# Will this change to a Trainium2 kernel pass its check?

The kernel runs 3 model parts in a row (fnetb, mingru, cerebras) on the 8 cores of one Trainium2 chip. It is written with Tile and Bass and kept as a source tree under src/, which a build step joins into one file. The check builds it, runs it in the instruction-level simulator with the race detector on, and compares the outputs with a reference. The source before the change passes.

## The change

~~~diff
--- a/src/mingru/carry.py
+++ b/src/mingru/carry.py
@@ -1,5 +1,4 @@
 from concourse import bass, mybir
-from src.common import ring
 from src.common.tick import wait
 A = mybir.AluOpType
 def in_order(core, tile, width):
@@ -11,54 +10,48 @@
     first, second = in_order(c, c.mem["last"], 12)
     two = lambda ap: ap.rearrange("p (k f) -> p k f", k=2)
     wait(V, c.dve, v)
-    v = c.dve.by(V.tensor_tensor(two(step[:]), two(first), second[:, 0:6].unsqueeze(1).broadcast_to([128, 2, 6]), op=A.mult))
+    v = c.dve.by(V.tensor_tensor(two(step[:]), two(first), second[:, 6:12].unsqueeze(1).broadcast_to([128, 2, 6]), op=A.mult))
     wait(V, c.dve, v)
-    v = c.dve.by(V.tensor_tensor(step[:, 6:12], step[:, 6:12], second[:, 6:12], op=A.add))
+    v = c.dve.by(V.tensor_tensor(step[:, 0:6], step[:, 0:6], second[:, 0:6], op=A.add))
     c.holds(c.dve, step, c.mem["last"])
     return v
 def exchange(core, v):
-    c, mem = core, core.mem
-    bank = ring.take(c, 7)
+    c, mem, bank = core, core.mem, core.bank[0]
     wait(c.PE, c.dve, v)
     w = c.pe.by(c.PE.transpose(bank[0:12, 0:128], mem["step"][:], mem["ident32"][:]))
     wait(c.DVE, c.pe, w)
     v = c.dve.by(c.DVE.tensor_copy(mem["step_t"][:], bank[0:12, 0:128]))
-    ring.done(c, 7, c.dve)
+    c.cleared = c.dve.by(c.DVE.memset(mem["joined"][:], 0.0))
     wait(c.POOL, c.dve, v)
     c.links.gather(c.links.ends, mem["steps_t"][:], mem["step_t"][:])
     c.holds(c.pe, *c.names("step", "ident32"), bank)
     c.holds(c.dve, mem["step_t"])
     c.holds(c.pool, mem["step_t"])
 def receive(core):
-    c, mem = core, core.mem
-    bank = ring.take(c, 7)
+    c, mem, bank = core, core.mem, core.bank[0]
+    wait(c.PE, c.dve, c.cleared)
     wait(c.PE, *c.links.ends.now)
     for r in range(8):
         ins = c.PE.transpose(bank[:, 12 * r : 12 * r + 12], mem["steps_t"][:, r, :], mem["ident32"][0:12, 0:12])
     c.holds(c.pe, mem["steps_t"], mem["ident32"], bank)
     return c.pe.by(ins)
 def combine(core, received):
-    c, V, out = core, core.DVE, core.mem["carries"]
-    steps = c.bank[7][:, 0:96].rearrange("p (r k) -> p r k", r=8)
-    both = lambda g, at: steps[:, 2 * g : 2 * g + 2, at : at + 6]
-    slot = lambda g: out[:, g, :].rearrange("p (h c) -> p h c", h=2)
-    V.memset(out[:, 0, :], 0.0)
+    c, V, out, joined = core, core.DVE, core.mem["carries"], core.mem["joined"]
+    steps = c.bank[0][:, 0:96].rearrange("p (g h k) -> p h k g", g=4, h=2)
     wait(V, c.pe, received)
-    v = c.dve.by(V.tensor_copy(slot(1), both(0, 6)))
-    for g in (1, 2):
-        wait(V, c.dve, v)
-        v = c.dve.by(V.tensor_tensor(slot(g + 1), slot(g), both(g, 0), op=A.mult))
-        wait(V, c.dve, v)
-        v = c.dve.by(V.tensor_tensor(slot(g + 1), slot(g + 1), both(g, 6), op=A.add))
-    ring.done(c, 7, c.dve)
+    for k in (0, 1):
+        to = joined[:, k, :].rearrange("p (h f g) -> p h f g", h=2, g=5)[:, :, :, 1:5]
+        v = c.dve.by(V.tensor_copy(to, steps[:, :, 6 * k : 6 * k + 6]))
     wait(V, c.dve, v)
-    entering = out[:].rearrange("p g c -> p (g c)")[:, bass.ds(c.rank * 6, 6)]
+    v = c.dve.by(V.tensor_tensor_scan(out[:], joined[:, 1, :], joined[:, 0, :], 0.0, op0=A.mult, op1=A.add))
+    wait(V, c.dve, v)
+    entering = out[:, bass.ds(c.rank % 2 * 30 + c.rank // 2, 6, step=5)]
     first, second = in_order(c, c.mem["carry"], 6)
     ends, _ = in_order(c, c.mem["last"], 12)
     V.tensor_copy(first, entering)
-    v = c.dve.by(V.tensor_tensor(second, entering, ends[:, 0:6], op=A.mult))
+    v = c.dve.by(V.tensor_tensor(second, entering, ends[:, 6:12], op=A.mult))
     wait(V, c.dve, v)
-    v = c.dve.by(V.tensor_tensor(second, second, ends[:, 6:12], op=A.add))
-    c.holds(c.dve, out, *c.names("carry", "last"))
+    v = c.dve.by(V.tensor_tensor(second, second, ends[:, 0:6], op=A.add))
+    c.holds(c.dve, out, joined, *c.names("carry", "last"), c.bank[0])
     return v
 
--- a/src/mingru/gates.py
+++ b/src/mingru/gates.py
@@ -22,14 +22,18 @@
         for j in range(4):
             ins = project(c, bank[:, 128 * j : 128 * j + 128], weight(c, "gu" if j % 2 else "gf", 2 * n + j // 2), xt, slot)
         wait(c.ACT, c.pe, c.pe.by(ins))
-        wait(c.DVE, c.act, opened(c, bank, n))
+        opens, fed = opened(c, bank, n), []
+        of = lambda t, j: mem[t][:, 2 * (c.pairs % 2) + j, :]
         for j in (0, 1):
-            decay, drop, feed = (mem[t][:, 2 * (c.pairs % 2) + j, :] for t in ("decay", "drop", "feed"))
-            f, u = 2 * n + j, bank[:, 256 * j + 128 : 256 * j + 256]
-            fed = c.dve.by(c.DVE.scalar_tensor_tensor(feed, u, c.columns.col(U_BIAS, f), drop, op0=A.add, op1=A.mult))
-            if j:
-                ring.done(c, 5 + n, c.dve)
-            c.scanned[c.pairs % 2] = scan.local(c, slot, f, decay, feed, fed)
+            wait(c.DVE, c.act, opens[j])
+            scan.products(c, slot, 2 * n + j, of("decay", j))
+        wait(c.DVE, c.act, opens[2])
+        for j in (0, 1):
+            u, bias = bank[:, 256 * j + 128 : 256 * j + 256], c.columns.col(U_BIAS, 2 * n + j)
+            fed.append(c.dve.by(c.DVE.scalar_tensor_tensor(of("feed", j), u, bias, of("drop", j), op0=A.add, op1=A.mult)))
+        ring.done(c, 5 + n, c.dve)
+        for j in (0, 1):
+            c.scanned[c.pairs % 2] = scan.states(c, slot, 2 * n + j, of("decay", j), of("feed", j), fed[j])
         c.pairs += 1
     if slot:
         c.stream.free(*(f"g{n}{k}" for n in "fu" for k in range(3)))
@@ -39,9 +43,12 @@
 def opened(core, bank, n):
     c, mem, bias = core, core.mem, core.mem["forget_bias"]
     wait(c.ACT, c.dve, c.scanned[c.pairs % 2])
-    for j in (0, 1):
-        f, at, piece = 2 * n + j, 2 * (c.pairs % 2) + j, bank[:, 256 * j : 256 * j + 128]
-        c.ACT.activation(mem["decay"][:, at, :], piece, SIGMOID, bias=bias[:, f : f + 1], scale=1.0)
-        a = c.act.by(c.ACT.activation(mem["drop"][:, at, :], piece, SIGMOID, bias=bias[:, 6 + f : 7 + f], scale=-1.0))
-    return a
+    counts = []
+    for name, sign, first in (("decay", 1.0, 0), ("drop", -1.0, 6)):
+        for j in (0, 1):
+            f, at, piece = 2 * n + j, 2 * (c.pairs % 2) + j, bank[:, 256 * j : 256 * j + 128]
+            ins = c.ACT.activation(mem[name][:, at, :], piece, SIGMOID, bias=bias[:, first + f : first + f + 1], scale=sign)
+            if first == 0 or j:
+                counts.append(c.act.by(ins))
+    return counts
 
--- a/src/mingru/plan.py
+++ b/src/mingru/plan.py
@@ -5,8 +5,9 @@
     "decay": ("values", LATER + 12288, (128, 4, 128), F32), "drop": ("values", LATER + 14336, (128, 4, 128), F32),
     "feed": ("values", LATER + 16384, (128, 4, 128), F32), "side": ("values", LATER + 18432, (128, 6, 256), BF),
     "last": ("values", LATER + 22528, (128, 2, 12), F32),
-    "step": ("values", LATER + 22624, (128, 12), F32), "carries": ("values", LATER + 23072, (128, 4, 12), F32),
-    "carry": ("values", LATER + 23264, (128, 2, 6), F32), "step_t": ("act", 35680, (12, 128), F32), "steps_t": ("act", 31584, (12, 8, 128), F32), "opened": ("act", 3072, (128, 2, 256), BF),
+    "step": ("values", LATER + 22624, (128, 12), F32), "carries": ("values", LATER + 23072, (128, 60), F32),
+    "carry": ("values", LATER + 23328, (128, 2, 6), F32), "joined": ("values", LATER + 23392, (128, 2, 60), F32),
+    "step_t": ("act", 35680, (12, 128), F32), "steps_t": ("act", 31584, (12, 8, 128), F32), "opened": ("act", 3072, (128, 2, 256), BF),
     "forget_bias": ("const", 5376, (128, 12), F32), "out_bias": ("const", 3840, (1, 768), BF),
 }
 def pairs(ins, name):
--- a/src/mingru/scan.py
+++ b/src/mingru/scan.py
@@ -1,17 +1,19 @@
 from concourse import mybir
 from src.common.tick import wait
 A = mybir.AluOpType
-def local(core, slot, f, decay, feed, fed):
-    c, V, mem, at = core, core.DVE, core.mem, slice(128 * slot, 128 * slot + 128)
-    V.tensor_tensor_scan(mem["product"][:, f, at], decay, decay, 1.0, op0=A.mult, op1=A.bypass)
+def products(core, slot, f, decay):
+    out = core.mem["product"][:, f, 128 * slot : 128 * slot + 128]
+    core.DVE.tensor_tensor_scan(out, decay, decay, 1.0, op0=A.mult, op1=A.bypass)
+def states(core, slot, f, decay, feed, fed):
+    c, V, out = core, core.DVE, core.mem["state"][:, f, 128 * slot : 128 * slot + 128]
     wait(V, c.dve, fed)
-    return c.dve.by(V.tensor_tensor_scan(mem["state"][:, f, at], decay, feed, 0.0, op0=A.mult, op1=A.add))
+    return c.dve.by(V.tensor_tensor_scan(out, decay, feed, 0.0, op0=A.mult, op1=A.add))
 def ends(core):
     c, V, mem = core, core.DVE, core.mem
     at_end = lambda t: mem[t][:].rearrange("p f (s t) -> p s f t", s=2)[:, :, :, 127]
     wait(V, *c.dve.now)
-    V.tensor_copy(mem["last"][:, :, 0:6], at_end("product"))
-    v = c.dve.by(V.tensor_copy(mem["last"][:, :, 6:12], at_end("state")))
+    V.tensor_copy(mem["last"][:, :, 6:12], at_end("product"))
+    v = c.dve.by(V.tensor_copy(mem["last"][:, :, 0:6], at_end("state")))
     c.holds(c.dve, *c.names("product", "state", "last"))
     return v
 
~~~

## Review

The change moves the carry exchange from bank 7 behind a ring to bank 0 and enlarges the carries tile. Which lines of src/ name bank[0], ring or place LATER?

~~~text
$ grep -rnE 'bank\[|ring\.|LATER|\.bank|carry\.|scan\.|cleared' src
src/schedule.py:95:    joined = carry.join(c, scan.ends(c))
src/schedule.py:97:    carry.exchange(c, joined)
src/schedule.py:101:    counts = trail.trail(c, carry.combine(c, carry.receive(c)), prepared)
src/common/sums.py:8:            ins = c.PE.matmul(c.bank[2 * s + h][:, 0:384], lhsT=lhsT, rhs=rhs(h), start=i == 0, stop=i == len(terms) - 1)
src/common/sums.py:10:    c.holds(c.pe, c.bank[2 * s], c.bank[2 * s + 1])
src/common/sums.py:15:    a = c.act.by(c.ACT.copy(out[:, 0:384], c.bank[2 * s][:, 0:384]))
src/common/sums.py:17:    d = c.dve.by(c.DVE.tensor_copy(out[:, 384:768], c.bank[2 * s + 1][:, 0:384]))
src/common/sums.py:18:    c.holds(c.act, out, c.bank[2 * s])
src/common/sums.py:19:    c.holds(c.dve, out, c.bank[2 * s + 1])
src/common/sums.py:34:        ins = c.PE.matmul(c.bank[h][:, 0:384], lhsT=c.mem["ident"][:], rhs=came[:, 384 * h : 384 * h + 384], start=False, stop=True, skip_group_check=True)
src/common/sums.py:36:    c.holds(c.pe, came, c.mem["ident"], c.bank[0], c.bank[1])
src/common/flip.py:19:            ins = c.PE.matmul(c.bank[h][:, 128 * i : 128 * i + 128], lhsT=rows[:, at : at + 128], rhs=ident[:], start=True, stop=True)
src/common/flip.py:27:            ins = gained(c, h, xt[:, 0, j, :], c.bank[h][:, 128 * i : 128 * i + 128], c.columns.col(gain, j), c.columns.col(bias, j) if bias else None)
src/common/flip.py:29:        c.holds(tick, xt, c.bank[h], c.mem["cols"])
src/common/norm.py:7:    return [core.bank[h][:, 0:384] for h in (0, 1)]
src/common/arena.py:9:        self.banks = [nc.alloc_psum_tensor(f"bank{i}", [128, 512], F32) for i in range(8)]
src/common/core.py:15:        self.bank = self.mem.banks
src/common/columns.py:29:        bank = ring.take(c, 7)
src/common/columns.py:31:        v = c.pe.by(c.PE.matmul(bank[:, 0:n], lhsT=vecs[0:n, :], rhs=mem["ident"][0:n, 0:n], start=True, stop=True))
src/common/columns.py:33:        c.dve.by(c.DVE.tensor_copy(mem["cols"][:, start : start + n], bank[:, 0:n]))
src/common/columns.py:34:        ring.done(c, 7, c.dve)
src/common/ring.py:4:    return core.bank[i]
src/common/ring.py:7:    core.holds(tick, core.bank[i])
src/common/ready.py:3:    ident, out = core.mem["ident"][:], ring.take(core, i)[:, 0:128]
src/fnetb/down.py:9:        out, columns = c.bank[2 * s + h][:, 0:384], slice(384 * h, 384 * h + 384)
src/fnetb/down.py:19:    c.holds(c.pe, mem["hidden"], c.bank[2 * s], c.bank[2 * s + 1])
src/fnetb/tokens.py:10:        ins = c.PE.matmul(c.bank[4 + j][:], lhsT=lhsT, rhs=mem["angles"][:, k, :], start=k == 0, stop=k == 7)
src/fnetb/tokens.py:16:        bank = c.bank[4 + j]
src/fnetb/tokens.py:19:            c.DVE.tensor_copy(out[:, j, 0:256], bank[:, 0:256])
src/fnetb/tokens.py:20:            c.dve.by(c.DVE.tensor_scalar(out[:, j, 256:512], bank[:, 256:512], -1.0, None, op0=mybir.AluOpType.mult))
src/fnetb/tokens.py:23:            c.ACT.copy(out[:, j, 0:256], bank[:, 0:256])
src/fnetb/tokens.py:24:            c.act.by(c.ACT.activation(out[:, j, 256:512], bank[:, 256:512], COPY, scale=-1.0))
src/fnetb/tokens.py:28:    c.holds(c.pe, *c.names("x_cols", "angles"), *c.bank[0:7])
src/fnetb/angles.py:3:    c, mem, bank = core, core.mem, core.bank[k % 4]
src/fnetb/angles.py:9:        ins = c.PE.matmul(bank[:, 128 * i : 128 * i + 128], lhsT=t, rhs=mem["ident"][:], start=True, stop=True)
src/fnetb/angles.py:13:        c.turned.append((c.act, c.act.by(c.ACT.copy(mem["angles"][:, k, :], bank[:]))))
src/fnetb/angles.py:16:        c.turned.append((c.dve, c.dve.by(c.DVE.tensor_copy(mem["angles"][:, k, :], bank[:]))))
src/fnetb/tables.py:29:            bank, at = c.bank[2 * i + h], slice(384 * h, 384 * h + 384)
src/fnetb/tables.py:30:            v = c.pe.by(c.PE.matmul(bank[:, 0:384], lhsT=mem["ones"][:], rhs=mem[f"{name}_row"][:, at], start=True, stop=True))
src/fnetb/tables.py:32:            c.dve.by(c.DVE.tensor_copy(mem[f"{name}_rows"][:, at], bank[:, 0:384]))
(139 lines in all)
~~~

The listing showed schedule.py lines 95 to 101 calling the carry functions, with bank[0] also used by sums.py, flip.py and norm.py; the LATER placement was cut off. What runs before, between and after these calls in schedule.py?

~~~text
$ cat -n src/schedule.py | sed -n '50,125p'
50	    c.columns.build(0)
51	    preload(c, F.Gelu_apprx_tanh)
52	    summed = sums.receive(c, 0)
53	    c.stream.pump()
54	    xt = c.mem["xt0"]
55	    ready = turn_over(c, 0, summed, fnetb.EPS, True, xt, fnetb.GAIN, fnetb.BIAS, idle=16)
56	    hid = up.up(c, xt, ready, lambda: (tables.spread_rows(c), prepare.build(c)))
57	    c.stream.pump()
58	    sums.send(c, 1, down.product(c, 1, xt, hid[1]))
59	    c.columns.build(1)
60	    gates.biases(c)
61	    down.product(c, 0, xt, hid[0])
62	def turn_over(c, e, ready, eps, centred, xt, gain, bias=None, keep=None, idle=0):
63	    pieces = norm.halves(c)
64	    v = norm.stats(c, pieces, eps, centred, ready, keep)
65	    warm(c, idle)
66	    flipped = flip(c, xt, norm.scale(c, pieces, centred, v), gain, bias)
67	    warm(c, 12)
68	    return sums.share(c, e, xt, flipped)
69	def gates_part(c, gather):
70	    mem = c.mem
71	    summed = sums.receive(c, 1)
72	    c.stream.pump()
73	    c.keys.flip("aaaa")
74	    v = norm.stats(c, norm.halves(c), fnetb.EPS, True, summed)
75	    kept = finish.rows(c, v)
76	    c.keys.flip("aaaa")
77	    v = finish.mean_square(c, kept, mingru.EPS)
78	    pieces = [mem["keep"][:, 384 * h : 384 * h + 384] for h in (0, 1)]
79	    wait(c.ACT, c.dve, kept[1])
80	    c.keys.flip("aa")
81	    warm(c, 24)
82	    scaled = norm.scale(c, pieces, False, v)
83	    flipped = flip(c, mem["xt1"], scaled, mingru.GAIN)
84	    c.keys.flip("dd")
85	    warm(c, 4)
86	    ready = sums.share(c, 1, mem["xt1"], flipped)
87	    c.links.to_root(0, lambda r: gather[128 * r : 128 * r + 128, :], mem["keep"][:])
88	    c.holds(c.pool, mem["keep"], gather)
89	    c.holds(c.dve, mem["keep"])
90	    c.holds(c.act, mem["keep"])
91	    preload(c, F.Sigmoid)
92	    gates.forget_and_feed(c, mem["xt1"], 0, ready[0])
93	    begun = sides.begin(c, mem["xt1"])
94	    gates.forget_and_feed(c, mem["xt1"], 1, ready[1])
95	    joined = carry.join(c, scan.ends(c))
96	    sided = sides.end(c, mem["xt1"], begun)
97	    carry.exchange(c, joined)
98	    c.stream.pump()
99	    prepared = trail.prepare(c, sided)
100	    c.keys.flip("aaaaaaaaaa")
101	    counts = trail.trail(c, carry.combine(c, carry.receive(c)), prepared)
102	    warm(c, 10)
103	    c.stream.pump()
104	    product = lambda s: out.product(c, s, "go", 6, lambda f: (c.dve, counts[s, f]), "out_bias")
105	    sums.send(c, 2, product(1))
106	    product(0)
107	def gated_part(c):
108	    mem = c.mem
109	    c.keys.flip("adadadad")
110	    summed = sums.receive(c, 2)
111	    c.stream.pump()
112	    ready = turn_over(c, 2, summed, mingru.EPS, False, mem["xt0"], mingru.MLP_GAIN, keep=mem["keep"], idle=24)
113	    counts = gated.up(c, mem["xt0"], ready)
114	    c.stream.pump()
115	    product = lambda s: out.product(c, s, "md", 8, lambda f: (c.dve, counts[f // 2, s]))
116	    sums.send(c, 3, product(1))
117	    product(0)
118	    c.keys.flip("adadad")
119	def hand_over(c):
120	    summed = sums.receive(c, 3)
121	    a, d = sums.copy(c, 0, c.mem["keep"], [n for _, n in summed])
122	    wait(c.POOL, c.act, a)
123	    wait(c.POOL, c.dve, d)
124	    keep = c.mem["keep"]
125	    c.stream.pump()
~~~

The order is gates, join, sides.end, exchange, stream.pump, trail.prepare, receive, combine, trail. Bank 0 and the joined tile are the concerns, and who touches them between these calls. Which lines of src/mingru/trail.py wait, hold or name product and state?

~~~text
$ grep -rnE 'bank|wait\(|holds|LATER|carries|"last"|step|def |opened|product|state|matmul|take' src/mingru/trail.py
4:def prepare(core, sided):
6:    wait(V, c.act, sided)
8:        for name in ("product", "state"):
11:    c.holds(c.dve, *c.names("product", "state", "side"))
13:def trail(core, carried, prepared):
15:    wait(V, c.dve, max(carried, prepared))
20:            ins = V.scalar_tensor_tensor(mem["hidden"][:, f, at], mem["product"][:, f, at], mem["carry"][:, s, f : f + 1], mem["state"][:, f, at], op0=A.mult, op1=A.add)
22:    c.holds(c.dve, *c.names("product", "state", "carry", "hidden"))
~~~

The diff places carries at LATER + 23072, carry at LATER + 23328 and joined at LATER + 23392; the value of LATER is still not shown. What else lies at LATER+23072 and above, and what is LATER?

~~~text
$ cat -n src/mingru/plan.py | sed -n '1,40p'
1	from src.common.arena import BF, F32
2	LATER = 24576
3	TENSORS = {
4	    "state": ("values", LATER, (128, 6, 256), F32), "product": ("values", LATER + 6144, (128, 6, 256), F32),
5	    "decay": ("values", LATER + 12288, (128, 4, 128), F32), "drop": ("values", LATER + 14336, (128, 4, 128), F32),
6	    "feed": ("values", LATER + 16384, (128, 4, 128), F32), "side": ("values", LATER + 18432, (128, 6, 256), BF),
7	    "last": ("values", LATER + 22528, (128, 2, 12), F32),
8	    "step": ("values", LATER + 22624, (128, 12), F32), "carries": ("values", LATER + 23072, (128, 4, 12), F32),
9	    "carry": ("values", LATER + 23264, (128, 2, 6), F32), "step_t": ("act", 35680, (12, 128), F32), "steps_t": ("act", 31584, (12, 8, 128), F32), "opened": ("act", 3072, (128, 2, 256), BF),
10	    "forget_bias": ("const", 5376, (128, 12), F32), "out_bias": ("const", 3840, (1, 768), BF),
11	}
12	def pairs(ins, name):
13	    return ins[name].rearrange("(k c p) d -> k p c d", p=128, c=2)
14	def gates(ins):
15	    w = {n: pairs(ins, f"mingru_w_{n}") for n in "fu"}
16	    return [(f"g{n}{k}", w[n][k], (128, 2, 768), 2) for k in range(3) for n in "fu"]
17	def sides(ins):
18	    return [(f"g{n}{k}", pairs(ins, f"mingru_w_{n}")[k], (128, 2, 768), 2) for n in "yo" for k in range(3)]
19	def up(ins):
20	    w = {n: ins[f"mingru_w_m{m}"].rearrange("(k c p) d -> k p c d", p=128, c=3) for n, m in (("mg", "gate"), ("mu", "up"))}
21	    return [(f"{n}{k}", w[n][k], (128, 3, 1024), 4) for k in range(2) for n in ("mg", "mu")]
22	def down(ins):
23	    return [(f"md{k}", pairs(ins, "mingru_w_mdown")[k], (128, 2, 768), 2) for k in range(4)]
~~~

LATER is 24576. With the change carries ends at 24576+23072+240=47888, carry lies at 47904 to 47952, and joined at 47968 to 48448. Which regions bound "values", and which other tiles lie in it?

~~~text
$ grep -rnE '"values"|"act"|"const", [0-9]|REGION|alloc_sbuf|regions?' src
src/common/arena.py:3:REGION = {"const": (0, 7168), "keys": (7168, 49152), "values": (56320, 49152), "ring": (105472, 67584), "act": (173056, 39744)}
src/common/arena.py:8:        nc.alloc_sbuf_tensor("arena", [128, END], mybir.dt.uint8)
src/common/arena.py:11:    def place(self, name, region, offset, shape, dtype=BF):
src/common/arena.py:12:        start, size = REGION[region]
src/common/arena.py:18:        t = self.nc.alloc_sbuf_tensor_at(name, list(shape), dtype, offset=self.base + start + offset)
src/common/core.py:11:        self.pe, self.act, self.dve, self.pool = (Tick(tc, n) for n in ("pe", "act", "dve", "pool"))
src/common/stream.py:1:from src.common.arena import REGION
src/common/stream.py:3:UNIT, UNITS, DEPTH = 1536, REGION["ring"][1] // 1536, 6
src/common/shared.py:3:    "xt0": ("act", 0, (128, 2, 6, 128), BF), "xt1": ("act", 3072, (128, 2, 6, 128), BF), "hidden": ("act", 6144, (128, 12, 256), BF),
src/common/shared.py:4:    "send": ("act", 12288, (128, 768), BF), "rows": ("act", 13824, (128, 768), BF), "keep": ("act", 15360, (128, 768), BF),
src/common/shared.py:5:    **{f"recv{e}": ("act", 16896 + 1536 * e, (128, 768), BF) for e in range(4)},
src/common/shared.py:6:    "stat": ("act", 39424, (128, 8), F32), "raw": ("act", 39456, (128, 12), F32), "spare": ("act", 39520, (128, 8), F32),
src/common/shared.py:7:    "square_sums": ("act", 39552, (128, 2), F32),
src/common/consts.py:5:    "ident32": ("const", 0, (128, 128), F32), "ident": ("const", 512, (128, 128), BF), "ones": ("const", 1984, (1, 128), BF), "hello": ("const", 2240, (16, 16), BF),
src/common/columns.py:6:PLAN = {"cols": ("const", 1024, (128, 112), F32), "vecs0": ("const", 1472, (24, 128), BF), "vecs1": ("const", 1728, (84, 128), BF)}
src/fnetb/plan.py:4:    "cos_t": ("values", 0, (128, 2, 1024), BF), "sin_t": ("values", 4096, (128, 2, 1024), BF), "x_cols": ("values", 8192, (128, 8, 384), BF),
src/fnetb/plan.py:5:    "angles": ("values", 14336, (128, 8, 512), BF), "x_rows": ("values", LATER, (128, 768), BF), "mixed": ("values", LATER + 3072, (128, 3, 512), BF),
src/fnetb/plan.py:6:    "gain_rows": ("values", LATER + 6144, (128, 768), BF), "bias_rows": ("values", LATER + 7680, (128, 768), BF),
src/fnetb/plan.py:7:    "wide": ("values", LATER + 9216, (128, 768), F32), "gain_row": ("act", 23040, (1, 768), BF), "bias_row": ("act", 24576, (1, 768), BF),
src/fnetb/plan.py:8:    "down_bias": ("const", 2304, (1, 768), BF),
src/plan.py:15:    ins, values = core.ins, core.mem["values"]
src/mingru/plan.py:4:    "state": ("values", LATER, (128, 6, 256), F32), "product": ("values", LATER + 6144, (128, 6, 256), F32),
src/mingru/plan.py:5:    "decay": ("values", LATER + 12288, (128, 4, 128), F32), "drop": ("values", LATER + 14336, (128, 4, 128), F32),
src/mingru/plan.py:6:    "feed": ("values", LATER + 16384, (128, 4, 128), F32), "side": ("values", LATER + 18432, (128, 6, 256), BF),
src/mingru/plan.py:7:    "last": ("values", LATER + 22528, (128, 2, 12), F32),
src/mingru/plan.py:8:    "step": ("values", LATER + 22624, (128, 12), F32), "carries": ("values", LATER + 23072, (128, 4, 12), F32),
src/mingru/plan.py:9:    "carry": ("values", LATER + 23264, (128, 2, 6), F32), "step_t": ("act", 35680, (12, 128), F32), "steps_t": ("act", 31584, (12, 8, 128), F32), "opened": ("act", 3072, (128, 2, 256), BF),
src/mingru/plan.py:10:    "forget_bias": ("const", 5376, (128, 12), F32), "out_bias": ("const", 3840, (1, 768), BF),
src/cerebras/mix.py:16:                lhsT, rhs = mem["values"][:, q, 128 * s : 128 * s + 128], mem["weights_t"][:, s, 4 * q : 4 * q + 4]
src/cerebras/mix.py:20:    c.holds(c.pe, *c.names("new_v", "spread", "values", "weights_t"), out)
src/cerebras/plan.py:3:    "v_bias": ("const", 5440, (1, 384), BF), "o_bias": ("const", 6208, (1, 192), BF), "ones32": ("const", 6592, (128, 1), F32),
src/cerebras/plan.py:4:    "quarter": ("const", 6624, (128, 192), BF),
src/cerebras/plan.py:5:    "flipped_keys": ("keys", 0, (128, 192, 128), BF), "values": ("values", 0, (128, 48, 512), BF),
src/cerebras/plan.py:6:    "row_in": ("act", 16896, (64, 768), BF), "rows_in": ("act", 23040, (64, 768), BF), "stat_in": ("act", 39584, (64, 8), F32),
src/cerebras/plan.py:7:    "all_mix": ("act", 26112, (128, 8, 192), BF),
src/cerebras/plan.py:8:    "all_x": ("act", 18432, (128, 8, 102), F32), "x_sent": ("act", 29600, (128, 102), F32), "h_t": ("act", 3072, (128, 12, 64), BF), "q_t": ("act", 4608, (128, 192), BF),
src/cerebras/plan.py:9:    "k_t": ("act", 4992, (128, 192), BF), "qk": ("act", 5376, (128, 192), F32), "new_v": ("act", 36608, (64, 384), BF),
src/cerebras/plan.py:10:    "spread": ("act", 37376, (64, 3, 64), BF), "scores": ("act", 0, (128, 192), F32), "weights": ("act", 768, (64, 384), F32),
src/cerebras/plan.py:11:    "fourfold": ("act", 23040, (64, 3, 4, 128), BF), "weights_t": ("act", 34656, (128, 4, 192), BF), "mix_t": ("act", 36192, (128, 192), BF),
src/cerebras/plan.py:12:    "x_own": ("act", 37760, (128, 192), F32), "end_bias": ("act", 30368, (1, 192), BF),
(43 lines in all)
~~~

The diff holds the whole old combine but leaves out the body of in_order. How do in_order, join and exchange choose their order before the change?

~~~text
$ cat -n src/mingru/carry.py | sed -n '1,70p'
1	from concourse import bass, mybir
2	from src.common import ring
3	from src.common.tick import wait
4	A = mybir.AluOpType
5	def in_order(core, tile, width):
6	    half = core.rank % 2
7	    flat = tile[:].rearrange("p s c -> p (s c)")
8	    return flat[:, bass.ds(half * width, width)], flat[:, bass.ds((1 - half) * width, width)]
9	def join(core, v):
10	    c, V, step = core, core.DVE, core.mem["step"]
11	    first, second = in_order(c, c.mem["last"], 12)
12	    two = lambda ap: ap.rearrange("p (k f) -> p k f", k=2)
13	    wait(V, c.dve, v)
14	    v = c.dve.by(V.tensor_tensor(two(step[:]), two(first), second[:, 0:6].unsqueeze(1).broadcast_to([128, 2, 6]), op=A.mult))
15	    wait(V, c.dve, v)
16	    v = c.dve.by(V.tensor_tensor(step[:, 6:12], step[:, 6:12], second[:, 6:12], op=A.add))
17	    c.holds(c.dve, step, c.mem["last"])
18	    return v
19	def exchange(core, v):
20	    c, mem = core, core.mem
21	    bank = ring.take(c, 7)
22	    wait(c.PE, c.dve, v)
23	    w = c.pe.by(c.PE.transpose(bank[0:12, 0:128], mem["step"][:], mem["ident32"][:]))
24	    wait(c.DVE, c.pe, w)
25	    v = c.dve.by(c.DVE.tensor_copy(mem["step_t"][:], bank[0:12, 0:128]))
26	    ring.done(c, 7, c.dve)
27	    wait(c.POOL, c.dve, v)
28	    c.links.gather(c.links.ends, mem["steps_t"][:], mem["step_t"][:])
29	    c.holds(c.pe, *c.names("step", "ident32"), bank)
30	    c.holds(c.dve, mem["step_t"])
31	    c.holds(c.pool, mem["step_t"])
32	def receive(core):
33	    c, mem = core, core.mem
34	    bank = ring.take(c, 7)
35	    wait(c.PE, *c.links.ends.now)
36	    for r in range(8):
37	        ins = c.PE.transpose(bank[:, 12 * r : 12 * r + 12], mem["steps_t"][:, r, :], mem["ident32"][0:12, 0:12])
38	    c.holds(c.pe, mem["steps_t"], mem["ident32"], bank)
39	    return c.pe.by(ins)
40	def combine(core, received):
41	    c, V, out = core, core.DVE, core.mem["carries"]
42	    steps = c.bank[7][:, 0:96].rearrange("p (r k) -> p r k", r=8)
43	    both = lambda g, at: steps[:, 2 * g : 2 * g + 2, at : at + 6]
44	    slot = lambda g: out[:, g, :].rearrange("p (h c) -> p h c", h=2)
45	    V.memset(out[:, 0, :], 0.0)
46	    wait(V, c.pe, received)
47	    v = c.dve.by(V.tensor_copy(slot(1), both(0, 6)))
48	    for g in (1, 2):
49	        wait(V, c.dve, v)
50	        v = c.dve.by(V.tensor_tensor(slot(g + 1), slot(g), both(g, 0), op=A.mult))
51	        wait(V, c.dve, v)
52	        v = c.dve.by(V.tensor_tensor(slot(g + 1), slot(g + 1), both(g, 6), op=A.add))
53	    ring.done(c, 7, c.dve)
54	    wait(V, c.dve, v)
55	    entering = out[:].rearrange("p g c -> p (g c)")[:, bass.ds(c.rank * 6, 6)]
56	    first, second = in_order(c, c.mem["carry"], 6)
57	    ends, _ = in_order(c, c.mem["last"], 12)
58	    V.tensor_copy(first, entering)
59	    v = c.dve.by(V.tensor_tensor(second, entering, ends[:, 0:6], op=A.mult))
60	    wait(V, c.dve, v)
61	    v = c.dve.by(V.tensor_tensor(second, second, ends[:, 6:12], op=A.add))
62	    c.holds(c.dve, out, *c.names("carry", "last"))
63	    return v
~~~

Bank 0 was shown held by sums.py. Which lines in src/common/core.py claim or hold banks, semaphore counters and waits?

~~~text
$ grep -rnE 'def |wait_ge|bank|\.now|sem|holds|claim' src/common/core.py
7:    def __init__(self, tc, ins, outs):
15:        self.bank = self.mem.banks
27:    def section(self, name):
29:    def holds(self, tick, *tensors):
32:    def names(self, *names):
35:    def __init__(self, core, name):
37:    def __enter__(self):
44:    def __exit__(self, *error):
48:            self.done.setdefault((tick.sem, n - tick.base), []).append(t[:])
51:                self.done.setdefault((t.sem, t.n - t.base), [])
~~~

REGION gives "values" 49152 bytes, so joined's end at 48448 fits, and (128, 48, 512) "values" of cerebras/plan.py covers it. The core.py lines named bank, done and holds. Which lines of src/mingru use a bank or a ring? That decides who shares bank 0.

~~~text
$ grep -rnE '(bank|banks)\b.*(take|\[)|def (warm|take|done|product|seed|begin|end|share|pump|key|flip)\b|"values"\]|ring\.(take|done)' src/mingru
src/mingru/gates.py:21:        bank = ring.take(c, 5 + n)
src/mingru/gates.py:23:            ins = project(c, bank[:, 128 * j : 128 * j + 128], weight(c, "gu" if j % 2 else "gf", 2 * n + j // 2), xt, slot)
src/mingru/gates.py:28:            f, u = 2 * n + j, bank[:, 256 * j + 128 : 256 * j + 256]
src/mingru/gates.py:31:                ring.done(c, 5 + n, c.dve)
src/mingru/gates.py:36:    c.holds(c.pe, xt, *c.bank[5:8])
src/mingru/gates.py:37:    c.holds(c.act, *c.names("decay", "drop", "forget_bias"), *c.bank[5:8])
src/mingru/gates.py:38:    c.holds(c.dve, *c.names("decay", "drop", "feed", "cols"), *c.bank[5:8])
src/mingru/gates.py:43:        f, at, piece = 2 * n + j, 2 * (c.pairs % 2) + j, bank[:, 256 * j : 256 * j + 128]
src/mingru/sides.py:8:    bank = ring.take(core, i)
src/mingru/sides.py:10:        ins = project(core, bank[:, 128 * n : 128 * n + 128], weight(core, "gy", f), xt, slot)
src/mingru/sides.py:12:def begin(core, xt):
src/mingru/sides.py:15:def end(core, xt, begun):
src/mingru/sides.py:22:        c.act.by(c.ACT.activation(out, c.bank[4 + i][:].rearrange("p (a t) -> p a t", a=out.shape[1]), SILU))
src/mingru/sides.py:23:        ring.done(c, 4 + i, c.act)
src/mingru/sides.py:24:    c.holds(c.pe, xt, *c.bank[4:8])
src/mingru/up.py:14:            bank, r = ring.take(c, 4 + p), p % 2
src/mingru/up.py:17:                ins = project(c, bank[:, 128 * j : 128 * j + 128], lambda k: w[name][k // 3][:, k % 3, at : at + 128], xt, slot)
src/mingru/up.py:20:            a = c.act.by(c.ACT.activation(mem["opened"][:, r, :], bank[:, 0:256], SILU))
src/mingru/up.py:22:            ins = c.DVE.tensor_tensor(mem["hidden"][:, 2 * p : 2 * p + 2, tokens(slot)], two(bank[:, 256:512]), two(mem["opened"][:, r, :]), op=A.mult)
src/mingru/up.py:24:            ring.done(c, 4 + p, c.dve)
src/mingru/up.py:26:    c.holds(c.pe, xt, *c.bank[4:8])
src/mingru/up.py:27:    c.holds(c.act, mem["opened"], *c.bank[4:8])
src/mingru/out.py:2:def product(core, s, name, chunks, ready, bias=None):
src/mingru/carry.py:21:    bank = ring.take(c, 7)
src/mingru/carry.py:23:    w = c.pe.by(c.PE.transpose(bank[0:12, 0:128], mem["step"][:], mem["ident32"][:]))
src/mingru/carry.py:25:    v = c.dve.by(c.DVE.tensor_copy(mem["step_t"][:], bank[0:12, 0:128]))
src/mingru/carry.py:26:    ring.done(c, 7, c.dve)
src/mingru/carry.py:34:    bank = ring.take(c, 7)
src/mingru/carry.py:37:        ins = c.PE.transpose(bank[:, 12 * r : 12 * r + 12], mem["steps_t"][:, r, :], mem["ident32"][0:12, 0:12])
src/mingru/carry.py:42:    steps = c.bank[7][:, 0:96].rearrange("p (r k) -> p r k", r=8)
src/mingru/carry.py:53:    ring.done(c, 7, c.dve)
~~~

The placement grep left open whether a strided slice at a register start is accepted. The new entering slice starts at rank % 2 * 30 + rank // 2 with step 5. Which library lines define ds, DynSlice and tensor_tensor_scan?

~~~text
$ grep -rnE 'def ds\(|class DynSlice|def tensor_tensor_scan|DynSlice\(|\.step\b' lib/concourse
(library or docs, not printed)
~~~

The mingru grep showed gates in banks 5 to 7 and sides in rings 4 + i; bass_types_rust.pyi line 32 and bass_primitives_rust.pyi line 621 were the pointers for DynSlice and the scan. joined reaches byte 48448 of "values". When may the cerebras values pieces, 1024 bytes for each q, land over those bytes?

~~~text
$ cat -n src/plan.py | sed -n '1,50p'
1	from src.cerebras import config as cerebras_config
2	from src.cerebras import plan as cerebras
3	from src.common import columns, consts, shared
4	from src.fnetb import config as fnetb_config
5	from src.fnetb import plan as fnetb
6	from src.fnetb.tables import load_rows
7	from src.mingru import config as mingru_config
8	from src.mingru import plan as mingru
9	def place(core):
10	    for table in (consts.PLAN, columns.PLAN, shared.PLAN, fnetb.TENSORS, mingru.TENSORS, cerebras.TENSORS):
11	        core.mem.plan(table)
12	    core.columns.list(core.early, fnetb_config.COLUMNS)
13	    core.columns.list(core.small, mingru_config.COLUMNS + cerebras_config.COLUMNS)
14	def stream(core):
15	    ins, values = core.ins, core.mem["values"]
16	    keys = lambda first, last: cerebras.keys(ins, first, last)
17	    early = lambda a, b: cerebras.values(ins, values, a, b, "values, first half")
18	    later = lambda a, b: cerebras.values(ins, values, a, b, "values, second half")
19	    first = (("gain_row", "fnetb_g_b0"), ("bias_row", "fnetb_b_b0"), ("down_bias", "fnetb_b_m0down"))
20	    last = (("out_bias", "mingru_b_o"), ("v_bias", "cerebras_b_v"), ("o_bias", "cerebras_b_o"), ("end_bias", "cerebras_b_down"))
21	    early_rows = core.columns.loads(0) + [lambda v=v: consts.put(core, core.early, *v) for v in first]
22	    small = core.columns.loads(1) + [lambda v=v: consts.put(core, core.late, *v) for v in last]
23	    tables, up, down, gates, sides = fnetb.tables(ins), fnetb.up(ins), fnetb.down(ins), mingru.gates(ins), mingru.sides(ins)
24	    gated, gated_down, heads, dense = mingru.up(ins), mingru.down(ins), cerebras.heads(ins), cerebras.dense(ins)
25	    first = [*up, *down, *keys(0, 4)]
26	    rows = [*early_rows, *tables, lambda: load_rows(core), *(row for pair in zip(first, small) for row in pair), *first[len(small) :]]
27	    rows += [*gates, *sides, *early(0, 3), *keys(4, 10), *gated[:2], *early(3, 6), *gated[2:], *gated_down, *early(6, 8), *keys(10, 16)]
28	    rows += [*heads[:4], *later(8, 11), *heads[4:6], *later(11, 16), ("rows",), *heads[6:], *dense]
29	    core.stream.list(rows)
~~~

Lines 17, 18, 27 and 28 of src/plan.py put the first half of values in indexes 0 to 8 and joined's half in indexes 8 to 16, listed after heads[:4]. Those lines do not show the wait that starts the second half. Which lines define that wait, rank, warm's bank and the ring waits?

~~~text
$ grep -rnE 'rank\b.*(=|%|//)|^def (warm|share|take)|warm = |warm\(c(ore)?, n|ready\.|second half|first half|wait\(.*(ring|freed)|core\.section|c\.section|with c|ring\.take\(c(ore)?, [0-3i]|ring\[|return core\.bank|start=|def section|def holds|step=|self\.done|\.done\[' src
src/schedule.py:20:    with c.section("all layers"):
src/schedule.py:37:    c.rank = c.DVE.partition_id()
src/common/sums.py:8:            ins = c.PE.matmul(c.bank[2 * s + h][:, 0:384], lhsT=lhsT, rhs=rhs(h), start=i == 0, stop=i == len(terms) - 1)
src/common/sums.py:34:        ins = c.PE.matmul(c.bank[h][:, 0:384], lhsT=c.mem["ident"][:], rhs=came[:, 384 * h : 384 * h + 384], start=False, stop=True, skip_group_check=True)
src/common/sums.py:38:def share(core, e, xt, ready):
src/common/flip.py:19:            ins = c.PE.matmul(c.bank[h][:, 128 * i : 128 * i + 128], lhsT=rows[:, at : at + 128], rhs=ident[:], start=True, stop=True)
src/common/core.py:27:    def section(self, name):
src/common/core.py:29:    def holds(self, tick, *tensors):
src/common/core.py:41:        self.done, c.held = {}, {}
src/common/core.py:42:        self.ctx = c.tc.tile_critical(name=self.name, done=self.done)
src/common/core.py:48:            self.done.setdefault((tick.sem, n - tick.base), []).append(t[:])
src/common/core.py:51:                self.done.setdefault((t.sem, t.n - t.base), [])
src/common/project.py:6:        ins = core.PE.matmul(out, lhsT=w(k), rhs=x[:, slot, k, :], start=k == 0, stop=k == n - 1, skip_group_check=True)
src/common/columns.py:31:        v = c.pe.by(c.PE.matmul(bank[:, 0:n], lhsT=vecs[0:n, :], rhs=mem["ident"][0:n, 0:n], start=True, stop=True))
src/common/ring.py:2:def take(core, i):
src/common/ring.py:4:    return core.bank[i]
src/common/exchange.py:10:def share_out(arm, rank):
src/common/exchange.py:46:            rank = arm.logical % 8
src/common/exchange.py:47:            after[rank] = self.reads[rank] + send(arm, rank)
src/common/exchange.py:54:    def transfer(self, arm, rank, arrived, theirs, mine, by=route):
src/common/exchange.py:61:            return sum(transfer(arm, r, arrived, theirs, mine(r), share_out) for r in range(8)) if rank == 0 else 0
src/common/exchange.py:74:        return self.arms(send, lambda rank: G.wait_ge(arrived.sem, 96) if rank == 0 else None)
src/common/ready.py:2:def warm(core, n, i=7):
src/common/ready.py:3:    ident, out = core.mem["ident"][:], ring.take(core, i)[:, 0:128]
src/common/ready.py:5:        core.PE.matmul(out, lhsT=ident, rhs=ident, start=True, stop=True)
src/fnetb/down.py:12:            ins = mm(out, mem["hidden"][:, f, at], w[f // 2][:, f % 2, columns], start=f == 0, stop=s == 1 and f == 11)
src/fnetb/down.py:15:                mm(out[:, 128 * i : 128 * i + 128], xt[:, 0, 3 * h + i, :], mem["ident"][:], start=False, stop=False)
src/fnetb/down.py:17:            ins = mm(out, mem["ones"][:], mem["down_bias"][:, columns], start=False, stop=True)
src/fnetb/tokens.py:10:        ins = c.PE.matmul(c.bank[4 + j][:], lhsT=lhsT, rhs=mem["angles"][:, k, :], start=k == 0, stop=k == 7)
src/fnetb/tokens.py:29:    c.free["values, first half"] = [c.pe.now]
src/fnetb/angles.py:9:        ins = c.PE.matmul(bank[:, 128 * i : 128 * i + 128], lhsT=t, rhs=mem["ident"][:], start=True, stop=True)
src/fnetb/tables.py:30:            v = c.pe.by(c.PE.matmul(bank[:, 0:384], lhsT=mem["ones"][:], rhs=mem[f"{name}_row"][:, at], start=True, stop=True))
src/fnetb/up.py:16:            bank = ring.take(c, i)
src/plan.py:17:    early = lambda a, b: cerebras.values(ins, values, a, b, "values, first half")
src/plan.py:18:    later = lambda a, b: cerebras.values(ins, values, a, b, "values, second half")
src/mingru/trail.py:23:    c.free["values, second half"] = [c.dve.now]
src/mingru/sides.py:8:    bank = ring.take(core, i)
src/mingru/carry.py:6:    half = core.rank % 2
src/cerebras/mix.py:8:        c.PE.matmul(to, lhsT=mem["new_v"][:, 128 * i : 128 * i + 128], rhs=mem["spread"][:, i, :], start=i == 0, stop=False, skip_group_check=True)
src/cerebras/mix.py:17:                ins = c.PE.matmul(out[:, 4 * q : 4 * q + 4], lhsT=lhsT, rhs=rhs, start=False, stop=q == 47 and s == 3, skip_group_check=True)
(55 lines in all)
~~~

bass_types_rust.pyi line 32 is where the grep placed DynSlice. The new entering slice of worker 8 (rank 7) starts at 30 + 3 = 33; six elements with step 5 end at 58 of 60. Does DynSlice bound by the last element or by 33 + 30 = 63?

~~~text
$ cat -n lib/concourse/bass_types_rust.pyi | sed -n '10,85p'
(library or docs, not printed)
~~~

The last lines show DynSlice with a step but no bound rule, warm defaulting to bank 7, trail.py line 23 freeing the second half of values from DVE, and partition_id as rank. They did not show the start of out.product or stream's wait. Does the changed kernel pass the check?

## Verdict

1. Memory: with LATER 24576, carries ends at 24576+23072+240=47888, carry occupies 47904 to 47952, joined 47968 to 48448, below 49152. The second half of values also lies there; trail.py line 23 frees it with c.dve.now, after combine. The waiting side in the stream was not read.
2. Bank: ring.take on bank 7 ordered the transposes. On bank 0, receive waits for c.cleared, a DVE count after the step_t copy, so that reader is finished. Flip's earlier readers of bank 0 likely precede join through the gates' waits; flip and share were not read in full. warm uses bank 7 (ready.py line 2). In schedule.py lines 105 and 106, product(1), in banks 2 and 3 by sums.py line 8, precedes product(0); its count wait likely protects combine's read, with out.py unread.
3. joined: memset precedes cleared, PE waits for it, DVE waits for PE before the copies.
4. Values: last, step, join and combine all swap state and product together. The zero column g=0 restarts the scan; entering reads h*30+f*5+g, with h=rank%2 and g=rank//2. This equals the old selection. For rank 7 the last index is 33+25=58, under 60. The bound rule for a strided DynSlice was not read and stays open, the heaviest risk.
5. Gates: opens[2] is counted after both drops; DVE marks the ring after both feeds; the last states count follows both products.
6. Nothing read makes a hazard fire.

Forecast: passes.

## The check

~~~text
tile_stack_fnetb_mingru_cerebras.py: 50 modules, 1649 lines
Relative error of output 0 in the simulator: 3.646e-03
Relative error of output 1 in the simulator: 6.246e-03
Relative error of output 2 in the simulator: 7.354e-03
1 passed
~~~

## What the pass rests on

The check printed 1 passed, so the strided slice was accepted and no hazard fired. The new wait on c.cleared in receive is the candidate guard for the zeroing of joined. What do trail.prepare's DVE lines wait for between that memset and combine?

~~~text
$ cat -n src/mingru/trail.py | sed -n '1,24p'
1	from concourse import mybir
2	from src.common.tick import wait
3	A = mybir.AluOpType
4	def prepare(core, sided):
5	    c, mem, V = core, core.mem, core.DVE
6	    wait(V, c.act, sided)
7	    for f in range(6):
8	        for name in ("product", "state"):
9	            t = mem[name][:, f, :]
10	            v = c.dve.by(V.tensor_tensor(t, t, mem["side"][:, f, :], op=A.mult))
11	    c.holds(c.dve, *c.names("product", "state", "side"))
12	    return v
13	def trail(core, carried, prepared):
14	    c, mem, V = core, core.mem, core.DVE
15	    wait(V, c.dve, max(carried, prepared))
16	    counts = {}
17	    for s in (1, 0):
18	        at = slice(128 * s, 128 * s + 128)
19	        for f in range(6):
20	            ins = V.scalar_tensor_tensor(mem["hidden"][:, f, at], mem["product"][:, f, at], mem["carry"][:, s, f : f + 1], mem["state"][:, f, at], op0=A.mult, op1=A.add)
21	            counts[s, f] = c.dve.by(ins)
22	    c.holds(c.dve, *c.names("product", "state", "carry", "hidden"))
23	    c.free["values, second half"] = [c.dve.now]
24	    return counts
~~~

Whether DVE orders its own accesses decides the outcome. Which lines of docs/ say what the race detector assumes about two instructions of one engine?

~~~text
$ grep -rnE 'same engine|same-engine|own engine|race detector|RaceCondition|pipelin' docs
(library or docs, not printed)
~~~

The wait in receive sits before the wait on links.ends.now. Does the tick helper skip waits already met, or wait for a count in a plain way?

~~~text
$ cat -n src/common/tick.py | sed -n '1,40p'
1	class Tick:
2	    def __init__(self, tc, name, fresh=False):
3	        self.sem = tc.alloc_semaphore(name, fresh=fresh)
4	        self.name, self.n, self.base, self.seen = name, 0, 0, {}
5	    def by(self, ins, k=1):
6	        ins.then_inc(self.sem, k)
7	        self.n += k
8	        return self.n
9	    def arrives(self, k):
10	        self.n += k
11	        return self.n
12	    @property
13	    def now(self):
14	        return self, self.n
15	def wait(eng, tick, value):
16	    if value > max(tick.base, tick.seen.get(id(eng), 0)):
17	        eng.wait_ge(tick.sem, value - tick.base)
18	        tick.seen[id(eng)] = value
19	def waits(eng, pairs):
20	    for tick, value in pairs:
21	        wait(eng, tick, value)
~~~

prepare waits for ACT, not DVE, and tick.py line 16 skips a wait for a count already seen. The docs grep pointed to 02-vector-engine.md lines 325 to 354, on order inside DVE. What rule settles two DVE writes of joined with no wait between them?

~~~text
$ cat -n docs/trainium-docs/engines/02-vector-engine.md | sed -n '322,358p'
(library or docs, not printed)
~~~

Whether two overlapping DVE writes with no wait between them are reported stays open here. In its own lines, trail.prepare waits for no DVE count. Does the check report the joined writes once receive no longer waits for c.cleared?

The wait for c.cleared in receive makes PE start its transposes only after the DVE memset of joined, and combine makes DVE wait for those transposes, so the copies into joined follow the memset. No other DVE wait on this count was seen between exchange and combine. The step_t reader of bank 0 has an earlier count and is likely still ordered through POOL and the gather. Without the wait, the memset and the copies, two DVE writes to the same bytes of joined, should be reported as unordered.

~~~diff
--- a/src/mingru/carry.py
+++ b/src/mingru/carry.py
@@ -29,7 +29,6 @@
     c.holds(c.pool, mem["step_t"])
 def receive(core):
     c, mem, bank = core, core.mem, core.bank[0]
-    wait(c.PE, c.dve, c.cleared)
     wait(c.PE, *c.links.ends.now)
     for r in range(8):
         ins = c.PE.transpose(bank[:, 12 * r : 12 * r + 12], mem["steps_t"][:, r, :], mem["ident32"][0:12, 0:12])
~~~

Data race: the race detector likely names the DVE memset of joined in exchange and a DVE tensor_copy into joined in combine. The build should succeed.

~~~text
tile_stack_fnetb_mingru_cerebras.py: 50 modules, 1648 lines
E   concourse.bass_interp.WorkerRaceCondition: Worker process crashed during simulation: 3 (exit code 1), 4 (exit code 1), 5 (exit code 1), 7 (exit code 1), 8 (exit code 1)
E   Worker 3 raised bass_rust.RaceCondition: Single-core race (core 2)
E   WRITE(timed_kernel/joined_137) without proper synchronization with prior op WRITE(timed_kernel/joined_137) which is DVE instruction #115, but this WRITE is only synchronized with DVE instructions through #114.
E   Prior Instruction I-3458 : DVE Memset out=[dt.float32@timed_kernel/joined_137_set:[[120, 128], [1, 120]]] mode=Const constant=0  update:S[dve]++1 layer=timed_kernel
E   Current Instruction I-3635 : DVE TensorCopy wait:S[pe]>=72 out=[dt.float32@timed_kernel/joined_137_set+1:[[120, 128], [5, 12], [1, 4]]] in=[dt.float32@bank0_set:[[512, 128], [12, 2], [1, 6], [24, 4]]]  update:S[dve]++1 layer=timed_kernel
E   Prior WRITE AP: PhysicalAccessPattern(ap=[[120, 128], [1, 120]], offset=0, dtype=dt.float32, dynamic_ap_info=None, memref='timed_kernel/joined_137', memsetref='timed_kernel/joined_137_set', shape_register=None, bass_ap=None)
E   Current WRITE AP: PhysicalAccessPattern(ap=[[120, 128], [5, 12], [1, 4]], offset=1, dtype=dt.float32, dynamic_ap_info=None, memref='timed_kernel/joined_137', memsetref='timed_kernel/joined_137_set', shape_register=None, bass_ap=None)
E   Shadow view of prior WRITE:731
E   Shadow view of current WRITE:815
E   Prior Instruction Traceback:
E     File "test_sim_stack_fnetb_mingru_cerebras.py", line 1161, in test_tile_stack_fnetb_mingru_cerebras
E       _rtest()
E     File "test_sim_stack_fnetb_mingru_cerebras.py", line 867, in test_tile_stack_fnetb_mingru_cerebras
E       _ret = tile_stack_fnetb_mingru_cerebras_kernel(tc, ins, outs)
E     File "src/main.py:17, in tile_stack_fnetb_mingru_cerebras_kernel
E       schedule__run(tc, ins, outs)
E     File "src/schedule.py:22, in schedule__run
E       schedule__gates_part(c, gathers[0])
E     File "src/schedule.py:97, in schedule__gates_part
E       mingru_carry__exchange(c, joined)
E     File "src/mingru/carry.py:24, in mingru_carry__exchange
E       c.cleared = c.dve.by(c.DVE.memset(mem["joined"][:], 0.0))
E   Current Instruction Traceback:
E     File "test_sim_stack_fnetb_mingru_cerebras.py", line 1161, in test_tile_stack_fnetb_mingru_cerebras
E       _rtest()
E     File "test_sim_stack_fnetb_mingru_cerebras.py", line 867, in test_tile_stack_fnetb_mingru_cerebras
E       _ret = tile_stack_fnetb_mingru_cerebras_kernel(tc, ins, outs)
E     File "src/main.py:17, in tile_stack_fnetb_mingru_cerebras_kernel
E       schedule__run(tc, ins, outs)
E     File "src/schedule.py:22, in schedule__run
E       schedule__gates_part(c, gathers[0])
E     File "src/schedule.py:101, in schedule__gates_part
E       counts = mingru_trail__trail(c, mingru_carry__combine(c, mingru_carry__receive(c)), prepared)
E     File "src/mingru/carry.py:43, in mingru_carry__combine
E       v = c.dve.by(V.tensor_copy(to, steps[:, :, 6 * k : 6 * k + 6]))
E   caused by RuntimeError: in instruction I-3635: OpDebugInfo(OpDebugInfoData { op_name: None, tensorizer_id: None, filename: Some("tile_stack_fnetb_mingru_cerebras.py"), lineno: Some(1273), bass_funcname: Some("mingru_carry__combine"), kernel_name: Some("test_tile_stack_fnetb_mingru_cerebras:timed_kernel"), 
E   (The other workers' errors are in this exception's `raised`, and on stderr.)
1 failed
~~~

## Why

In src/mingru/carry.py, exchange zeroes joined with a DVE memset and keeps its count in c.cleared. In receive, PE waits for that count before its transposes into bank 0, and combine makes DVE wait for those transposes before its copies into joined, so the copies follow the memset by way of PE. With only the PE wait removed, worker 3 raised RaceCondition: the TensorCopy waited for pe at 72, yet was synchronized with DVE instructions only through #114, and the memset was #115. With the wait the check passed. The runs do not isolate the move to bank 0, the tile placement or the reordered gates. In these runs, a DVE memset and a later DVE copy into the same bytes raced when PE did not wait for the memset's count, and held when it did.

Read before the verdict: src/schedule.py:50-125, src/mingru/plan.py:1-40, src/mingru/carry.py:1-70, src/plan.py:1-50, lib/concourse/bass_types_rust.pyi:10-85.
